# Will this change to a Trainium2 kernel pass its check?

The kernel runs 4 model parts in a row (aimv2, gmlpb, mamba370, rnnt) on the 8 cores of one Trainium2 chip. It is written with Tile and Bass and kept as a source tree under src/, which a build step joins into one file. The check builds it, runs it in the instruction-level simulator with the race detector on, and compares the outputs with a reference. The source before the change passes.

## The change

~~~diff
--- a/src/aimv2/attention.py
+++ b/src/aimv2/attention.py
@@ -1,43 +1,74 @@
-from src.aimv2.config import CHUNKS, E, PARTS, SCALE, T, TILES
+from src.aimv2.config import CHUNKS, E, SCALE, T, TILES
 from src.common.arena import BF16
 from src.common.env import ACT, ALU, AX
 from src.common.tokens import A, B0, C0
-def owner_view(mix, part, tile):
+HALF = TILES // 2
+def owner_view(mix, tile):
     t0 = 128 * tile
     n, col, t0 = (64, 0, t0) if t0 < B0 else (32, A, t0 - B0) if t0 < C0 else (64, 0, t0 - C0)
     return mix[:, t0 // n : (t0 + 128) // n, col : col + n]
-class Attention:
-    def __init__(self, env, qkv):
-        self.env, self.qkv, self.n = env, qkv, 0
-    def run(self, part, mix, banks):
-        for i in PARTS[part][1]:
-            self.block(i, owner_view(mix, part, i), *banks[self.n % len(banks)])
-            self.n += 1
-        return mix
-    def block(self, i, out, s_bank, t_bank):
-        env, nc, qkv, ident = self.env, self.env.nc, self.qkv, self.env.consts.ident
-        s = env.bank(s_bank, [128, 1536])
+class Block:
+    def __init__(self, env, qkv, mix, i, s_bank, t_banks):
+        self.env, self.qkv, self.i, self.out = env, qkv, i, owner_view(mix, i)
+        self.s_bank, self.t_banks = s_bank, t_banks
+    def scores(self):
+        env, nc, qkv = self.env, self.env.nc, self.qkv
+        self.s, st = env.bank(self.s_bank, [128, 1536]), env.tile("att_s")
+        self.top, self.bias, self.total, self.inv = (st[:, j : j + 1] for j in range(4))
         for t0, n in CHUNKS:
-            nc.tensor.matmul(s[:, t0 : t0 + n], qkv.qT[:, 128 * i : 128 * i + 128], qkv.kT[:, t0 : t0 + n], start=True, stop=True)
-        st = env.tile("att_s")
-        top, bias, total, inv = (st[:, j : j + 1] for j in range(4))
-        nc.vector.tensor_reduce(out=top, in_=s[:, :T], axis=AX.X, op=ALU.max)
-        nc.vector.tensor_scalar(out=bias, in0=top, scalar1=-SCALE, scalar2=None, op0=ALU.mult)
-        p, pt = env.tile("att_p"), env.tile("att_pt")
-        nc.scalar.activation(out=p[:], in_=s[:, :T], func=ACT.Exp, bias=bias, scale=SCALE, accum_out=total)
-        nc.vector.reciprocal(out=inv, in_=total)
-        half = TILES // 2
-        for h in range(2):
-            ps = env.bank(t_bank, [128, half, 128], BF16)
-            for j in range(half):
-                nc.tensor.transpose(out=ps[:, j, :], in_=p[:, 128 * (half * h + j) : 128 * (half * h + j + 1)], identity=ident[:])
-            (nc.scalar.copy if h == 0 else nc.vector.tensor_copy)(out=pt[:, half * h : half * h + half, :], in_=ps[:])
-        o = env.bank(s_bank + 2, [128, E])
+            nc.tensor.matmul(self.s[:, t0 : t0 + n], qkv.qT[:, 128 * self.i : 128 * self.i + 128], qkv.kT[:, t0 : t0 + n], start=True, stop=True)
+    def top_of_row(self):
+        nc = self.env.nc
+        nc.vector.tensor_reduce(out=self.top, in_=self.s[:, :T], axis=AX.X, op=ALU.max)
+        nc.vector.tensor_scalar(out=self.bias, in0=self.top, scalar1=-SCALE, scalar2=None, op0=ALU.mult)
+    def exp(self):
+        self.p, self.pt = self.env.tile("att_p"), self.env.tile("att_pt")
+        self.env.nc.scalar.activation(out=self.p[:], in_=self.s[:, :T], func=ACT.Exp, bias=self.bias, scale=SCALE, accum_out=self.total)
+    def turn(self, h):
+        nc, ps = self.env.nc, self.env.bank(self.t_banks[h], [128, HALF, 128], BF16)
+        for j in range(HALF):
+            nc.tensor.transpose(out=ps[:, j, :], in_=self.p[:, 128 * (HALF * h + j) : 128 * (HALF * h + j + 1)], identity=self.env.consts.ident[:])
+        (nc.vector.tensor_copy if h else nc.scalar.copy)(out=self.pt[:, HALF * h : HALF * h + HALF, :], in_=ps[:])
+    def values(self):
+        env, nc = self.env, self.env.nc
+        o, self.o = env.bank(self.s_bank + 2, [128, E]), env.tile("att_o")
         for j in range(TILES):
-            nc.tensor.matmul(o[:], pt[:, j, :], qkv.v[:, j, :], start=j == 0, stop=j == TILES - 1)
-        scaled = env.tile("att_o")
-        nc.vector.tensor_scalar(out=scaled[:], in0=o[:], scalar1=inv, scalar2=None, op0=ALU.mult)
-        ps = env.bank(t_bank, [128, 128], BF16)
-        nc.tensor.transpose(out=ps[:], in_=scaled[:], identity=ident[:])
-        nc.scalar.copy(out=out, in_=ps[:].rearrange("p (c n) -> p c n", c=out.shape[1]))
+            nc.tensor.matmul(o[:], self.pt[:, j, :], self.qkv.v[:, j, :], start=j == 0, stop=j == TILES - 1)
+        nc.vector.reciprocal(out=self.inv, in_=self.total)
+        nc.vector.tensor_scalar(out=self.o[:], in0=o[:], scalar1=self.inv, scalar2=None, op0=ALU.mult)
+    def emit(self):
+        ps = self.env.bank(self.t_banks[0], [128, 128], BF16)
+        self.env.nc.tensor.transpose(out=ps[:], in_=self.o[:], identity=self.env.consts.ident[:])
+        self.env.nc.scalar.copy(out=self.out, in_=ps[:].rearrange("p (c n) -> p c n", c=self.out.shape[1]))
+def pipelined(env, qkv, mix, tiles):
+    blocks = [Block(env, qkv, mix, i, 3 * (n % 2), (6, 7)) for n, i in enumerate(tiles)]
+    blocks[0].scores()
+    blocks[0].top_of_row()
+    for n, b in enumerate(blocks):
+        b.exp()
+        if n + 1 < len(blocks):
+            blocks[n + 1].scores()
+            blocks[n + 1].top_of_row()
+        if n:
+            blocks[n - 1].emit()
+        b.turn(0)
+        b.turn(1)
+        b.values()
+    blocks[-1].emit()
+def in_background(env, qkv, mix, tiles):
+    for i in tiles:
+        b = Block(env, qkv, mix, i, 4, (7, 7))
+        b.scores()
+        b.top_of_row()
+        yield
+        b.exp()
+        yield
+        b.turn(0)
+        yield
+        b.turn(1)
+        yield
+        b.values()
+        yield
+        b.emit()
+        yield
 
--- a/src/aimv2/mlp.py
+++ b/src/aimv2/mlp.py
@@ -1,13 +1,21 @@
 from src.aimv2.config import DK, GROUP, HT, LOADS
 from src.common.env import ACT, ALU
+from src.common.tables import EXP_TANH, use
 N = 96
+def silu_times(env, out, tmp, gate, up):
+    nc = env.nc
+    use(env, EXP_TANH)
+    nc.scalar.activation(out=tmp, in_=gate, func=ACT.Tanh, scale=0.5)
+    nc.vector.scalar_tensor_tensor(out=tmp, in0=tmp, scalar=1.0, in1=gate, op0=ALU.add, op1=ALU.mult)
+    nc.vector.scalar_tensor_tensor(out=out, in0=tmp, scalar=0.5, in1=up, op0=ALU.mult, op1=ALU.mult)
 class Mlp:
     def __init__(self, env):
         self.env, self.w, self.down = env, [], {}
-    def load_up(self):
+    def load_up(self, first, last):
         env = self.env
         src = [env.ins[f"aimv2_w_{n}"].rearrange("(k p) h -> p k h", p=128) for n in ("gate", "up")]
-        for i, (m0, n) in enumerate(LOADS):
+        for i in range(first, last):
+            m0, n = LOADS[i]
             w = env.tile(f"w_gu{i}")
             for j in range(2):
                 env.stream.load(w[:, j], src[j][:, :, 128 * m0 : 128 * (m0 + n)])
@@ -28,10 +36,10 @@
                     w, m = self.w[m0 + i]
                     for k in range(DK):
                         nc.tensor.matmul(ps[:, j, i, :], w[:, j, k, 128 * m : 128 * m + 128], h2[:, k, :], start=k == 0, stop=k == DK - 1)
-            act = env.tile("act_ab")
-            nc.scalar.activation(out=act[:], in_=ps[:, 0], func=ACT.Silu)
-            nc.vector.tensor_tensor(out=self.hid[:, m0 : m0 + GROUP, :], in0=act[:], in1=ps[:, 1], op=ALU.mult)
-            self.accumulate(acc, 0, range(m0, m0 + GROUP))
+            silu_times(env, self.hid[:, m0 : m0 + GROUP, :], env.tile("act_ab")[:], ps[:, 0], ps[:, 1])
+            if m0:
+                self.accumulate(acc, 0, range(m0 - GROUP, m0))
+        self.accumulate(acc, 0, range(HT - GROUP, HT))
         self.close(acc, 0)
         return self.y0T
     def accumulate(self, acc, half, tiles):
--- a/src/aimv2/mlp_tp.py
+++ b/src/aimv2/mlp_tp.py
@@ -1,7 +1,8 @@
 from concourse import bass
 from src.aimv2.config import DK, TP, TP_TILES
+from src.aimv2.mlp import silu_times
 from src.common.arena import BF16
-from src.common.env import ACT, ALU
+from src.common.env import ALU
 from src.common.exchange import exchange
 from src.common.tokens import C, CORES
 def mlp_tp(env, x2, h2):
@@ -20,8 +21,7 @@
             for k in range(DK):
                 nc.tensor.matmul(ps[j][:n], w[:, j, k, h0 : h0 + n], flat[:, :, k, :], start=k == 0, stop=k == DK - 1)
         act = env.tile("act_c")
-        nc.scalar.activation(out=act[:n], in_=ps[0][:n].rearrange("p r c -> p (r c)"), func=ACT.Silu)
-        nc.vector.tensor_tensor(out=hid[:n, m, :], in0=act[:n], in1=ps[1][:n].rearrange("p r c -> p (r c)"), op=ALU.mult)
+        silu_times(env, hid[:n, m, :], act[:n], *(p[:n].rearrange("p r c -> p (r c)") for p in ps))
     banks = env.banks([6, 7])
     for d in range(DK):
         ps = banks.tile([128, CORES, C])
--- a/src/aimv2/norm_in.py
+++ b/src/aimv2/norm_in.py
@@ -3,23 +3,30 @@
 from src.common.arena import BF16
 from src.common.env import ACT, ALU
 from src.common.norms import rsqrt
+from src.common.tables import LOG_EXP, use
 from src.common.tokens import A, B, B0, C, C0
 def norm_in(env, qkv):
     nc, x, banks = env.nc, env.ins["aimv2_x"], env.banks([0, 1])
+    tiles = [env.tile("x") for _ in range(TILES)]
     for i in range(TILES):
-        xt = env.tile("x")
-        env.stream.load(xt[:], x[128 * i : 128 * i + 128, :])
-        if i == 1:
-            qkv.load()
-        sq, rs, xn = env.tile("x_sq"), env.tile("x_rs"), env.tile("xn")
-        nc.scalar.activation(out=sq[:], in_=xt[:], func=ACT.Square, accum_out=rs[:])
+        env.stream.load(tiles[i][:], x[128 * i : 128 * i + 128, :])
+        if i in (1, 3, 5):
+            qkv.load("kvq"[i // 2])
+    use(env, LOG_EXP)
+    for i in range(0, TILES, 2):
+        sq, rs = env.tile("x_sq"), env.tile("x_rs")
+        for j in range(2):
+            nc.scalar.activation(out=sq[:], in_=tiles[i + j][:], func=ACT.Square, accum_out=rs[:, j : j + 1])
         rsqrt(env, rs[:], rs[:], 1.0 / D)
-        nc.vector.tensor_scalar(out=xn[:], in0=xt[:], scalar1=rs[:], scalar2=None, op0=ALU.mult)
-        ps = banks.tile([128, DK, 128], BF16)
-        for k in range(DK):
-            nc.tensor.transpose(out=ps[:, k, :], in_=xn[:, 128 * k : 128 * k + 128], identity=env.consts.ident[:])
-        nc.vector.tensor_copy(out=qkv.hT[:, :, 128 * i : 128 * i + 128], in_=ps[:])
-        qkv.after_tile(i)
+        xn = [env.tile("xn") for _ in range(2)]
+        for j in range(2):
+            nc.vector.tensor_scalar(out=xn[j][:], in0=tiles[i + j][:], scalar1=rs[:, j : j + 1], scalar2=None, op0=ALU.mult)
+        for j in range(2):
+            ps = banks.tile([128, DK, 128], BF16)
+            for k in range(DK):
+                nc.tensor.transpose(out=ps[:, k, :], in_=xn[j][:, 128 * k : 128 * k + 128], identity=env.consts.ident[:])
+            nc.vector.tensor_copy(out=qkv.hT[:, :, 128 * (i + j) : 128 * (i + j + 1)], in_=ps[:])
+        qkv.after_tile(i + 1)
 def own_x(env, part):
     nc, x, pid = env.nc, env.ins["aimv2_x"], env.pid
     rows = PARTS[part][0]
--- a/src/aimv2/plan.py
+++ b/src/aimv2/plan.py
@@ -3,10 +3,10 @@
 from src.common.arena import BF16, F32, Buf
 def bufs():
     b = {
-        "x": Buf([128, 1024], BF16, "a_norm", "a_norm", 4),
-        "xn": Buf([128, 1024], BF16, "a_norm", "a_norm", 3),
+        "x": Buf([128, 1024], BF16, "a_norm", "a_norm", 10),
+        "xn": Buf([128, 1024], BF16, "a_norm", "a_norm", 4),
         "x_sq": Buf([128, 1024], BF16, "a_norm", "a_norm", 2),
-        "x_rs": Buf([128, 1], F32, "a_norm", "a_norm", 4),
+        "x_rs": Buf([128, 2], F32, "a_norm", "a_norm", 4),
         "hT": Buf([128, DK, T], BF16, "a_norm", "a_att"),
         "w_qkv": Buf([128, 3, DK, E], BF16, "start", "a_att"),
         "qT": Buf([128, T], BF16, "a_qkv", "c_att"),
@@ -20,12 +20,12 @@
         "w_dn0": Buf([128, HT, 512], BF16, "a_att2", "a_mlp"),
         "w_dn1": Buf([128, HT, 512], BF16, "a_mlp", "a_rest"),
         "hid_ab": Buf([128, HT, 96], BF16, "a_mlp", "a_rest"),
-        "act_ab": Buf([128, 2, 96], BF16, "a_mlp", "a_mlp", 3),
+        "act_ab": Buf([128, 2, 96], F32, "a_mlp", "a_mlp", 3),
         "y0_ab": Buf([96, 1024], BF16, "a_rest", "g_out"),
         "w_guC": Buf([128, 2, DK, 352], BF16, "c_att", "c_up"),
         "w_dnC": Buf([128, 3, 1024], BF16, "c_att", "c_down"),
         "h2_c_all": Buf([128, DK, 512], BF16, "c_up", "c_up"),
-        "act_c": Buf([128, 512], BF16, "c_up", "c_up", 2),
+        "act_c": Buf([128, 512], F32, "c_up", "c_up", 2),
         "hid_c": Buf([128, 3, 512], BF16, "c_up", "c_down"),
         "part_c": Buf([128, 8, DK, 64], BF16, "c_down", "c_down"),
         "sums_c": Buf([128, 8, DK, 64], BF16, "c_down", "c_down"),
--- a/src/aimv2/qkv.py
+++ b/src/aimv2/qkv.py
@@ -6,18 +6,17 @@
         self.hT, self.w = env.tile("hT"), env.tile("w_qkv")
         self.qT, self.kT, self.v = (env.tile(n) for n in ("qT", "kT", "v"))
         self.banks = env.banks([2, 3, 4, 5])
-    def load(self):
-        env = self.env
-        for j, key in ((1, "k"), (2, "v"), (0, "q")):
-            env.stream.load(self.w[:, j], env.ins[f"aimv2_w_{key}"].rearrange("(k p) e -> p k e", p=128))
-            for k in range(DK):
-                env.nc.vector.tensor_scalar(out=self.w[:, j, k, :], in0=self.w[:, j, k, :], scalar1=self.vec.col("g_a", k), scalar2=None, op0=ALU.mult)
+    def load(self, key):
+        self.env.stream.load(self.w[:, "qkv".index(key)], self.env.ins[f"aimv2_w_{key}"].rearrange("(k p) e -> p k e", p=128))
+    def fold(self, j):
+        for k in range(DK):
+            self.env.nc.vector.tensor_scalar(out=self.w[:, j, k, :], in0=self.w[:, j, k, :], scalar1=self.vec.col("g_a", k), scalar2=None, op0=ALU.mult)
     def project(self, j, dst, t0, n):
         env, nc = self.env, self.env.nc
         ps = self.banks.tile([128, 512])
         for k in range(DK):
             nc.tensor.matmul(ps[:, :n], self.w[:, j, k, :], self.hT[:, k, t0 : t0 + n], start=k == 0, stop=k == DK - 1)
-        nc.scalar.copy(out=dst[:, t0 : t0 + n], in_=ps[:, :n])
+        nc.vector.tensor_copy(out=dst[:, t0 : t0 + n], in_=ps[:, :n])
     def value(self, tiles):
         nc, ps = self.env.nc, self.banks.tile([128, 4, E])
         for c, i in enumerate(tiles):
@@ -27,6 +26,9 @@
     def after_tile(self, i):
         for t0, n in CHUNKS:
             if 128 * (i + 1) == t0 + n:
+                if t0 == 0:
+                    for j in (1, 2, 0):
+                        self.fold(j)
                 self.project(1, self.kT, t0, n)
                 self.value(range(t0 // 128, (t0 + n) // 128))
                 if t0 < 768:
--- a/src/aimv2/stages.py
+++ b/src/aimv2/stages.py
@@ -1,5 +1,5 @@
-from src.aimv2.attention import Attention
-from src.aimv2.config import E
+from src.aimv2.attention import in_background, pipelined
+from src.aimv2.config import PARTS
 from src.aimv2.emit import emit
 from src.aimv2.mlp import Mlp
 from src.aimv2.mlp_tp import mlp_tp
@@ -14,31 +14,32 @@
         self.vec = Vectors(env, "aimv2", [("g_a", ins["aimv2_g_a"], 128), ("g_m", ins["aimv2_g_m"], 128)], 7)
     def critical(self):
         env = self.env
-        qkv = Qkv(env, self.vec)
+        self.qkv = qkv = Qkv(env, self.vec)
         norm_in(env, qkv)
-        self.w_o = env.tile("w_o")
-        self.mlp = Mlp(env)
-        self.mlp.load_up()
+        self.w_o, self.mlp, mix = env.tile("w_o"), Mlp(env), env.tile("mix_ab")
+        self.mlp.load_up(0, 2)
         self.xT = {p: own_x(env, p) for p in ("ab", "c")}
         env.stream.load(self.w_o[:], env.ins["aimv2_w_o"].rearrange("(k p) d -> p k d", p=128))
-        self.att = Attention(env, qkv)
-        mix = self.att.run("ab", env.tile("mix_ab"), [(0, 6), (3, 7)])
+        self.mlp.load_up(2, 6)
+        self.mlp.load_down(0)
+        pipelined(env, qkv, mix, PARTS["ab"][1])
+        got = env.tile("got_ab")
+        exchange(env, [(got[:], mix[:])], rearrange="R p S k -> S p R k")
         qkv.query_c()
-        self.mlp.load_down(0)
-        x2, h2 = self.after_attention("ab", mix, [0, 1], 2, None)
+        env.background.add(self.background())
+        env.background.step(6)
+        x2, h2 = oproj(env, "ab", self.w_o, got, self.xT["ab"], self.vec, [0, 1], 2)
         env.y0T = self.mlp.run(h2, x2)
-    def after_attention(self, part, mix, banks, rms_bank, stream):
-        env = self.env
-        got = env.tile(f"got_{part}")
-        exchange(env, [(got[:], mix[:])], stream, rearrange="R p S k -> S p R k")
-        return oproj(env, part, self.w_o, got, self.xT[part], self.vec, banks, rms_bank)
     def rest(self):
         self.mlp.load_down(1)
         y0T = self.mlp.finish()
         self.env.y0_rows = emit(self.env, "ab", y0T, 3)
     def background(self):
-        env = self.env
-        mix = self.att.run("c", env.tile("mix_c"), [(4, 7)])
-        x2, h2 = self.after_attention("c", mix, [4, 5], 6, "bg")
+        env, mix, got = self.env, self.env.tile("mix_c"), self.env.tile("got_c")
+        yield from in_background(env, self.qkv, mix, PARTS["c"][1])
+        exchange(env, [(got[:], mix[:])], "bg", rearrange="R p S k -> S p R k")
+        yield
+        x2, h2 = oproj(env, "c", self.w_o, got, self.xT["c"], self.vec, [4, 5], 6)
+        yield
         emit(env, "c", mlp_tp(env, x2, h2), 4)
 
--- /dev/null
+++ b/src/common/background.py
@@ -0,0 +1,18 @@
+class Background:
+    def __init__(self):
+        self.queue, self.done = [], 0
+    def add(self, gen):
+        self.queue.append(gen)
+    def step(self, n=1):
+        for _ in range(n):
+            while self.queue:
+                try:
+                    next(self.queue[0])
+                    self.done += 1
+                    break
+                except StopIteration:
+                    self.queue.pop(0)
+    def finish(self):
+        while self.queue:
+            self.step()
+
--- a/src/common/consts.py
+++ b/src/common/consts.py
@@ -7,14 +7,14 @@
     "ones": Buf([128, 128], BF16, "start", LAST),
     "tri": Buf([128, 512], BF16, "start", LAST),
     "causal": Buf([128, 128], F32, "start", LAST),
-    "half": Buf([128, 128], F32, "start", LAST),
+    "eps": Buf([128, 1], F32, "start", LAST),
 }
 class Consts:
     def __init__(self, env):
         nc = env.nc
         one = env.tile("one32")
-        self.half = env.tile("half")
-        nc.vector.memset(self.half[:], -0.5)
+        self.eps = env.tile("eps")
+        nc.vector.memset(self.eps[:], 1e-05)
         self.ident, self.ones, self.tri, self.causal = (env.tile(n) for n in ("ident", "ones", "tri", "causal"))
         nc.gpsimd.memset(one[:], 1.0)
         nc.gpsimd.affine_select(out=self.ident[:], in_=one[:, :128], pattern=[[-1, 128]], compare_op=ALU.is_equal, fill=0.0, base=0, channel_multiplier=1)
--- a/src/common/norms.py
+++ b/src/common/norms.py
@@ -1,10 +1,9 @@
 from src.common.env import ACT, ALU
-def log_exp_tables(env):
-    env.nc.scalar.preload_act_table_set("natural_log_exp_and_others")
+from src.common.tables import LOG_EXP, use
 def rsqrt(env, out, in_, scale):
-    nc, n = env.nc, in_.shape[-1]
-    nc.vector.tensor_scalar(out=out, in0=in_, scalar1=scale, scalar2=1e-05, op0=ALU.mult, op1=ALU.add)
-    nc.gpsimd.tensor_tensor(out=out, in0=out, in1=env.consts.half[: in_.shape[0], :n], op=ALU.pow)
+    use(env, LOG_EXP)
+    env.nc.scalar.activation(out=out, in_=in_, func=ACT.Ln, scale=scale, bias=env.consts.eps[: in_.shape[0], :])
+    env.nc.scalar.activation(out=out, in_=out, func=ACT.Exp, scale=-0.5)
 def rms_scale(env, ps, sq, rs, x, nk, size):
     nc = env.nc
     nc.scalar.activation(out=sq, in_=x, func=ACT.Square)
--- /dev/null
+++ b/src/common/tables.py
@@ -0,0 +1,7 @@
+LOG_EXP, EXP_TANH = "natural_log_exp_and_others", "exp_and_others"
+GELU, SILU, SIGMOID = "gelu_apprx_tanh_and_others", "silu_and_others", "sigmoid_and_others"
+def use(env, name):
+    if getattr(env, "act_table", None) != name:
+        env.act_table = name
+        env.nc.scalar.preload_act_table_set(name)
+
--- a/src/gmlpb/params.py
+++ b/src/gmlpb/params.py
@@ -42,7 +42,7 @@
             ps = env.bank(t % 2, [128, T], BF16)
             for s in range(TILES):
                 nc.tensor.transpose(out=ps[:, 128 * s : 128 * s + 128], in_=wp[:, s, 128 * t : 128 * t + 128], identity=env.consts.ident[:])
-            nc.any.tensor_copy(out=self.w_posT[:, t, :], in_=ps[:])
+            (nc.vector.tensor_copy if t % 2 else nc.scalar.copy)(out=self.w_posT[:, t, :], in_=ps[:])
     def outer(self):
         env = self.env
         self.w_out, self.b_out = env.tile("g_w_out"), env.tile("g_b_out")
--- a/src/gmlpb/project.py
+++ b/src/gmlpb/project.py
@@ -1,9 +1,11 @@
 from src.common.env import ACT
+from src.common.tables import GELU, use
 from src.common.tokens import A, B, B0, CORES
 from src.gmlpb.config import DK, MY, P, TILES
 def side_half(env, prm, h_all):
     nc, banks = env.nc, env.banks([0, 1, 2, 3])
     side, st = env.tile("g_side"), env.tile("g_st")
+    use(env, GELU)
     for t in range(TILES):
         ps = banks.tile([128, MY])
         for k in range(DK):
--- a/src/mamba370/conv.py
+++ b/src/mamba370/conv.py
@@ -1,7 +1,9 @@
 from src.common.env import ACT
+from src.common.tables import SILU, use
 from src.mamba370.config import T, TAPS
 def conv(env, prm, u):
     nc, banks = env.nc, env.banks([0, 1, 2, 3])
+    use(env, SILU)
     for c in (2, 3, 0, 1):
         ps = banks.tile([128, T])
         for j in range(TAPS):
--- a/src/mamba370/decay.py
+++ b/src/mamba370/decay.py
@@ -15,6 +15,6 @@
         ps = banks.tile([128, T])
         for a in range(TILES):
             nc.tensor.matmul(ps[:, 128 * a :], da[:, a, h : h + 1].to_broadcast([128, 128]), tri[:, : T - 128 * a], start=a == 0, stop=a == TILES - 1)
-        nc.any.tensor_copy(out=run_t[:, h, :], in_=ps[:])
+        (nc.vector.tensor_copy if h % 2 else nc.scalar.copy)(out=run_t[:, h, :], in_=ps[:])
     return run_t, run_r
 
--- a/src/mamba370/emit.py
+++ b/src/mamba370/emit.py
@@ -6,6 +6,6 @@
     nc, ps, y = env.nc, env.bank(0, [A, OUT // 128, 128], BF16), env.tile("y2")
     for d in range(OUT // 128):
         nc.tensor.transpose(out=ps[:, d, :], in_=y2T[:, d, :], identity=env.consts.ident[:])
-    nc.any.tensor_copy(out=y[:], in_=ps[:].rearrange("p k d -> p (k d)"))
+    nc.scalar.copy(out=y[:], in_=ps[:].rearrange("p k d -> p (k d)"))
     to_output(env, "y2", y, seq_rows(env.outs[2]))
 
--- a/src/mamba370/mix.py
+++ b/src/mamba370/mix.py
@@ -1,14 +1,16 @@
 from src.common.arena import BF16
 from src.common.env import ACT, ALU
+from src.common.tables import LOG_EXP, use
 from src.common.tokens import by_owner, seq_views
 from src.mamba370.config import E, MYH, T, TILES
 def mix_heads(env, prm, u, gate, dt, run_t, run_r):
     nc, ut = env.nc, u[:, :, 3:]
+    use(env, LOG_EXP)
     send, cb, vdt = (env.tile(f"m_{n}") for n in ("send", "cb", "vdt"))
     for b in range(TILES):
         ps, n = env.bank(2, [128, T]), T - 128 * b
         nc.tensor.matmul(ps[:, :n], ut[:, 2, 128 * b : 128 * b + 128], ut[:, 3, 128 * b :], start=True, stop=True)
-        nc.any.tensor_copy(out=cb[:, b, 128 * b :], in_=ps[:, :n])
+        (nc.vector.tensor_copy if b % 2 else nc.scalar.copy)(out=cb[:, b, 128 * b :], in_=ps[:, :n])
         ps = env.bank(3, [128, 2, 128], BF16)
         for c in range(2):
             nc.tensor.transpose(out=ps[:, c, :], in_=ut[:, c, 128 * b : 128 * b + 128], identity=env.consts.ident[:])
--- a/src/mamba370/project.py
+++ b/src/mamba370/project.py
@@ -1,4 +1,5 @@
 from src.common.env import ACT, ALU
+from src.common.tables import LOG_EXP, SILU, use
 from src.mamba370.config import COLS, DK, MYH, T, TILES
 def project(env, prm, h_all):
     nc, banks = env.nc, env.banks([0, 1, 2, 3])
@@ -16,6 +17,7 @@
         if c < 4:
             nc.vector.tensor_copy(out=u[:, c, 3:], in_=ps[:])
         else:
+            use(env, SILU)
             nc.scalar.activation(out=gate[:, c - 4, :], in_=ps[:], func=ACT.Silu)
     return u, gate, dt
 def softplus(env, out, in_, prm):
@@ -23,6 +25,7 @@
     x, e = env.tile("m_sp0"), env.tile("m_sp1")
     nc.vector.tensor_tensor(out=x[:], in0=in_, in1=prm.heads[:, 0:1, :].to_broadcast(shape), op=ALU.add)
     nc.vector.scalar_tensor_tensor(out=e[:], in0=x[:], scalar=-1.0, in1=x[:], op0=ALU.mult, op1=ALU.min)
+    use(env, LOG_EXP)
     nc.scalar.activation(out=e[:], in_=e[:], func=ACT.Exp)
     nc.scalar.activation(out=e[:], in_=e[:], func=ACT.Ln, bias=1.0)
     nc.vector.scalar_tensor_tensor(out=out, in0=x[:], scalar=0.0, in1=e[:], op0=ALU.max, op1=ALU.add)
--- a/src/rnnt/recur.py
+++ b/src/rnnt/recur.py
@@ -1,8 +1,10 @@
 from src.common.env import ACT, ALU
+from src.common.tables import SIGMOID, use
 from src.rnnt.config import DK, SEQS, STEPS
 def recur(env, prm, d):
     nc, trail = env.nc, env.tile("r_trail")
     state = env.tile("r_state")
+    use(env, SIGMOID)
     nc.vector.tensor_copy(out=state[:], in_=prm.h0T[:])
     for i in range(STEPS):
         prev = prm.h0T[:] if i == 0 else trail[:, :, i - 1, :]
--- a/src/schedule.py
+++ b/src/schedule.py
@@ -1,6 +1,8 @@
+from concourse import mybir
 from src.aimv2 import plan as aimv2_plan
 from src.aimv2.stages import Aimv2
 from src.common import consts
+from src.common.background import Background
 from src.common.env import Env
 from src.common.stream import Stream
 from src.gmlpb import plan as gmlpb_plan
@@ -9,6 +11,7 @@
 from src.mamba370.stages import Mamba
 from src.rnnt import plan as rnnt_plan
 from src.rnnt.stages import Rnnt
+E = mybir.EngineType
 STAGES = """start a_norm a_qkv a_att a_att2 a_oproj a_mlp g_w g_in a_rest m_w g_spat g_out m_in m_mix r_w m_out r_in m_emit
 r_rec r_mlp c_att c_oproj c_up c_down end""".split()
 def run(tc, ins, outs):
@@ -16,6 +19,9 @@
     with Env(tc, ins, outs, STAGES, bufs) as env:
         env.stream, env.consts = Stream(env), consts.Consts(env)
         aimv2, gmlpb, mamba, rnnt = Aimv2(env), Gmlpb(env), Mamba(env), Rnnt(env)
+        env.background = Background()
+        manual = tc.manual_schedule(engines={E.PE, E.Activation, E.DVE, E.SP})
+        manual.__enter__()
         aimv2.critical()
         gmlpb.load()
         gmlpb.enter()
@@ -31,5 +37,6 @@
         rnnt.recur()
         mamba.emit()
         rnnt.finish()
-        aimv2.background()
+        env.background.finish()
+        manual.__exit__(None, None, None)
 
~~~

## Review

The change puts the PE, Activation, DVE and SP engines under manual_schedule from aimv2.critical() to the end of the run and holds tiles longer in the aimv2 stages. What does src/common/arena.py say about tile placement?

~~~text
$ grep -rnE . src/common/arena.py
1:from dataclasses import dataclass
2:from math import prod
3:from concourse import mybir
4:BF16, F32 = mybir.dt.bfloat16, mybir.dt.float32
5:LIMIT, BANK = 206 * 1024, 2048
6:@dataclass
7:class Buf:
8:    shape: list
9:    dtype: object
10:    born: str
11:    dies: str
12:    slots: int = 1
13:    @property
14:    def bytes(self):
15:        size = prod(self.shape[1:]) * (2 if self.dtype == BF16 else 4)
16:        return (size + 31) // 32 * 32 * self.slots
17:def place(bufs, stages):
18:    at, done = {}, []
19:    for name, b in sorted(bufs.items(), key=lambda kv: (-kv[1].bytes, kv[0])):
20:        lo, hi = stages.index(b.born), stages.index(b.dies)
21:        assert lo <= hi, name
22:        off = 0
23:        for o, size, l, h in sorted(done):
24:            if l <= hi and lo <= h and o < off + b.bytes and off < o + size:
25:                off = o + size
26:        at[name] = off
27:        done.append((off, b.bytes, lo, hi))
28:    top = max(o + s for o, s, _, _ in done)
29:    assert top <= LIMIT, f"SBUF plan needs {top} of {LIMIT} bytes"
30:    return at
31:class Arena:
32:    def __init__(self, env, stages, bufs):
33:        self.bufs, self.at, self.count = bufs, place(bufs, stages), {}
34:        self.sbuf, self.psum = env.pool("arena"), env.psum_pool("banks")
35:    def tile(self, name, shape=None):
36:        b, n = self.bufs[name], self.count.get(name, 0)
37:        self.count[name] = n + 1
38:        off = self.at[name] + b.bytes // b.slots * (n % b.slots)
39:        return self.sbuf.tile(list(shape or b.shape), b.dtype, offset=off, name=f"{name}_{n}")
40:    def bank(self, i, shape, dtype=F32):
(48 lines in all)
~~~

Arena places each tile by the bytes, birth and death of its Buf entry. The change edits src/aimv2/plan.py for x, xn, x_rs, act_ab and act_c. Which tiles share the lifetimes, and which sizes are set?

~~~text
$ cat -n src/aimv2/plan.py | sed -n '1,51p'
1	from src.aimv2.config import DK, E, HEADS, HT, LOADS, PARTS, T, TILES
2	from src.common import vectors
3	from src.common.arena import BF16, F32, Buf
4	def bufs():
5	    b = {
6	        "x": Buf([128, 1024], BF16, "a_norm", "a_norm", 4),
7	        "xn": Buf([128, 1024], BF16, "a_norm", "a_norm", 3),
8	        "x_sq": Buf([128, 1024], BF16, "a_norm", "a_norm", 2),
9	        "x_rs": Buf([128, 1], F32, "a_norm", "a_norm", 4),
10	        "hT": Buf([128, DK, T], BF16, "a_norm", "a_att"),
11	        "w_qkv": Buf([128, 3, DK, E], BF16, "start", "a_att"),
12	        "qT": Buf([128, T], BF16, "a_qkv", "c_att"),
13	        "kT": Buf([128, T], BF16, "a_qkv", "c_att"),
14	        "v": Buf([128, TILES, E], BF16, "a_qkv", "c_att"),
15	        "att_p": Buf([128, T], BF16, "a_att", "c_att", 2),
16	        "att_pt": Buf([128, TILES, 128], BF16, "a_att", "c_att", 2),
17	        "att_s": Buf([128, 4], F32, "a_att", "c_att", 4),
18	        "att_o": Buf([128, E], BF16, "a_att", "c_att", 2),
19	        "w_o": Buf([128, HEADS, 1024], BF16, "a_norm", "c_oproj"),
20	        "w_dn0": Buf([128, HT, 512], BF16, "a_att2", "a_mlp"),
21	        "w_dn1": Buf([128, HT, 512], BF16, "a_mlp", "a_rest"),
22	        "hid_ab": Buf([128, HT, 96], BF16, "a_mlp", "a_rest"),
23	        "act_ab": Buf([128, 2, 96], BF16, "a_mlp", "a_mlp", 3),
24	        "y0_ab": Buf([96, 1024], BF16, "a_rest", "g_out"),
25	        "w_guC": Buf([128, 2, DK, 352], BF16, "c_att", "c_up"),
26	        "w_dnC": Buf([128, 3, 1024], BF16, "c_att", "c_down"),
27	        "h2_c_all": Buf([128, DK, 512], BF16, "c_up", "c_up"),
28	        "act_c": Buf([128, 512], BF16, "c_up", "c_up", 2),
29	        "hid_c": Buf([128, 3, 512], BF16, "c_up", "c_down"),
30	        "part_c": Buf([128, 8, DK, 64], BF16, "c_down", "c_down"),
31	        "sums_c": Buf([128, 8, DK, 64], BF16, "c_down", "c_down"),
32	        "y0_c": Buf([64, 1024], BF16, "c_down", "c_down"),
33	    }
34	    for i, (_, n) in enumerate(LOADS):
35	        b[f"w_gu{i}"] = Buf([128, 2, DK, 128 * n], BF16, "a_norm", "a_mlp")
36	    for part, att, o, up, end in (("ab", "a_att", "a_oproj", "a_mlp", "a_rest"), ("c", "c_att", "c_oproj", "c_up", "c_down")):
37	        n = PARTS[part][0]
38	        b |= {
39	            f"x_own_{part}": Buf([n, 1024], BF16, "a_qkv", "a_qkv"),
40	            f"xT_{part}": Buf([128, DK, n], BF16, "a_qkv", o),
41	            f"mix_{part}": Buf([128, HEADS, n], BF16, att, o),
42	            f"got_{part}": Buf([128, HEADS, n], BF16, o, o),
43	            f"x2_{part}": Buf([128, DK, n], F32, o, end),
44	            f"xg_{part}": Buf([128, DK, n], BF16, o, o),
45	            f"sq_{part}": Buf([128, DK, n], BF16, o, o),
46	            f"rs_{part}": Buf([128, n], F32, o, o),
47	            f"h2_{part}": Buf([128, DK, n], BF16, o, up),
48	            f"y0T_{part}": Buf([128, DK, n], BF16, up, end),
49	        }
50	    b["y0T_ab"].dies = "g_in"
51	    return b | vectors.bufs("aimv2", 16, "start", "c_oproj")
~~~

The change wraps most of src/schedule.py in a manual schedule. What is the order of STAGES and of the stage calls there?

~~~text
$ cat -n src/schedule.py | sed -n '1,34p'
1	from src.aimv2 import plan as aimv2_plan
2	from src.aimv2.stages import Aimv2
3	from src.common import consts
4	from src.common.env import Env
5	from src.common.stream import Stream
6	from src.gmlpb import plan as gmlpb_plan
7	from src.gmlpb.stages import Gmlpb
8	from src.mamba370 import plan as mamba_plan
9	from src.mamba370.stages import Mamba
10	from src.rnnt import plan as rnnt_plan
11	from src.rnnt.stages import Rnnt
12	STAGES = """start a_norm a_qkv a_att a_att2 a_oproj a_mlp g_w g_in a_rest m_w g_spat g_out m_in m_mix r_w m_out r_in m_emit
13	r_rec r_mlp c_att c_oproj c_up c_down end""".split()
14	def run(tc, ins, outs):
15	    bufs = consts.BUFS | aimv2_plan.bufs() | gmlpb_plan.bufs() | mamba_plan.bufs() | rnnt_plan.bufs()
16	    with Env(tc, ins, outs, STAGES, bufs) as env:
17	        env.stream, env.consts = Stream(env), consts.Consts(env)
18	        aimv2, gmlpb, mamba, rnnt = Aimv2(env), Gmlpb(env), Mamba(env), Rnnt(env)
19	        aimv2.critical()
20	        gmlpb.load()
21	        gmlpb.enter()
22	        aimv2.rest()
23	        mamba.load()
24	        gmlpb.spatial()
25	        gmlpb.finish()
26	        mamba.enter()
27	        mamba.mix()
28	        rnnt.load()
29	        mamba.finish()
30	        gmlpb.emit()
31	        rnnt.recur()
32	        mamba.emit()
33	        rnnt.finish()
34	        aimv2.background()
~~~

STAGES orders a_att before a_att2; in src/aimv2/plan.py hT and w_qkv die at a_att and w_dn0 is born at a_att2. mix_c is born at c_att and got_c at c_oproj, but both are now requested in critical. First hazards: bytes of w_dn0 against hT and w_qkv, and of mix_c and got_c against later tiles. The diff moves load_down(0) ahead of the ab attention; query_c stays behind that attention and now also follows the exchange. What does query_c in src/aimv2/qkv.py read?

~~~text
$ cat -n src/aimv2/qkv.py | sed -n '1,35p'
1	from src.aimv2.config import CHUNKS, DK, E, TILES
2	from src.common.env import ALU
3	class Qkv:
4	    def __init__(self, env, vec):
5	        self.env, self.vec = env, vec
6	        self.hT, self.w = env.tile("hT"), env.tile("w_qkv")
7	        self.qT, self.kT, self.v = (env.tile(n) for n in ("qT", "kT", "v"))
8	        self.banks = env.banks([2, 3, 4, 5])
9	    def load(self):
10	        env = self.env
11	        for j, key in ((1, "k"), (2, "v"), (0, "q")):
12	            env.stream.load(self.w[:, j], env.ins[f"aimv2_w_{key}"].rearrange("(k p) e -> p k e", p=128))
13	            for k in range(DK):
14	                env.nc.vector.tensor_scalar(out=self.w[:, j, k, :], in0=self.w[:, j, k, :], scalar1=self.vec.col("g_a", k), scalar2=None, op0=ALU.mult)
15	    def project(self, j, dst, t0, n):
16	        env, nc = self.env, self.env.nc
17	        ps = self.banks.tile([128, 512])
18	        for k in range(DK):
19	            nc.tensor.matmul(ps[:, :n], self.w[:, j, k, :], self.hT[:, k, t0 : t0 + n], start=k == 0, stop=k == DK - 1)
20	        nc.scalar.copy(out=dst[:, t0 : t0 + n], in_=ps[:, :n])
21	    def value(self, tiles):
22	        nc, ps = self.env.nc, self.banks.tile([128, 4, E])
23	        for c, i in enumerate(tiles):
24	            for k in range(DK):
25	                nc.tensor.matmul(ps[:, c, :], self.hT[:, k, 128 * i : 128 * i + 128], self.w[:, 2, k, :], start=k == 0, stop=k == DK - 1)
26	        nc.vector.tensor_copy(out=self.v[:, tiles[0] : tiles[-1] + 1, :], in_=ps[:, : len(tiles)])
27	    def after_tile(self, i):
28	        for t0, n in CHUNKS:
29	            if 128 * (i + 1) == t0 + n:
30	                self.project(1, self.kT, t0, n)
31	                self.value(range(t0 // 128, (t0 + n) // 128))
32	                if t0 < 768:
33	                    self.project(0, self.qT, t0, min(n, 768 - t0))
34	    def query_c(self):
35	        self.project(0, self.qT, 768, 512)
~~~

The size of w_dn0, hT and w_qkv depends on DK, T, E and HT. What values does src/aimv2/config.py give?

~~~text
$ grep -rnE . src/aimv2/config.py
1:from src.common.tokens import A, B, C
2:T, D, DK = 1280, 1024, 8
3:HEADS, E = 8, 128
4:HID, HT, TP = 2816, 22, 352
5:SCALE = 0.088388348
6:CHUNKS = [(0, 512), (512, 512), (1024, 256)]
7:TILES = T // 128
8:PARTS = {"ab": (A + B, range(0, 6)), "c": (C, range(6, 10))}
9:TP_TILES = [(0, 128), (128, 128), (256, 96)]
10:GROUP = 2
11:LOADS = [(0, 4), (4, 4), (8, 4), (12, 4), (16, 4), (20, 2)]
~~~

The meaning of the added block tc.manual_schedule is unknown so far. Where do the docs describe manual_schedule?

~~~text
$ grep -rnE manual_schedule docs
(library or docs, not printed)
~~~

The grep pointed to the Tile page docs/trainium-docs/programming-models/02-tile.md. Background allocates mix_c and got_c at its first step. What happens when a tile is placed by offset on the bytes of an older one?

~~~text
$ cat -n docs/trainium-docs/programming-models/02-tile.md | sed -n '44,72p'
(library or docs, not printed)
~~~

The question on manual order is answered by the same page at line 184. What does it refuse, and how do DMAs behave inside the region?

~~~text
$ cat -n docs/trainium-docs/programming-models/02-tile.md | sed -n '180,240p'
(library or docs, not printed)
~~~

The page allows tiles with offsets to overlap: the first write of such a tile is held back until older tiles that share its bytes are used no more. On an engine that a manual region orders, the build ends in a deadlock if an instruction requires a slot whose release comes only from something written later on that same engine, and a DMA counts for its starting engine. So the true placement decides, and the hazard on mix_c stands. Which sizes does src/common give?

~~~text
$ grep -rnE '^[A-Z_0-9, ]+ ?= |Buf\(|for .* in|def bufs' src/common
src/common/tokens.py:1:CORES = 8
src/common/tokens.py:2:A, B, C = 64, 32, 64
src/common/tokens.py:3:B0, C0 = CORES * A, CORES * (A + B)
src/common/tokens.py:4:SEQ = 60
src/common/tokens.py:15:    pairs = [(slice(6 * i, 6 * i + 6), out[48 * i : 48 * i + 48, :].rearrange("(c j) d -> j c d", j=6)) for i in range(10)]
src/common/arena.py:4:BF16, F32 = mybir.dt.bfloat16, mybir.dt.float32
src/common/arena.py:5:LIMIT, BANK = 206 * 1024, 2048
src/common/arena.py:19:    for name, b in sorted(bufs.items(), key=lambda kv: (-kv[1].bytes, kv[0])):
src/common/arena.py:23:        for o, size, l, h in sorted(done):
src/common/arena.py:28:    top = max(o + s for o, s, _, _ in done)
src/common/consts.py:3:LAST = "end"
src/common/consts.py:4:BUFS = {
src/common/consts.py:5:    "one32": Buf([128, 512], F32, "start", "start"),
src/common/consts.py:6:    "ident": Buf([128, 128], BF16, "start", LAST),
src/common/consts.py:7:    "ones": Buf([128, 128], BF16, "start", LAST),
src/common/consts.py:8:    "tri": Buf([128, 512], BF16, "start", LAST),
src/common/consts.py:9:    "causal": Buf([128, 128], F32, "start", LAST),
src/common/consts.py:10:    "half": Buf([128, 128], F32, "start", LAST),
src/common/consts.py:18:        self.ident, self.ones, self.tri, self.causal = (env.tile(n) for n in ("ident", "ones", "tri", "causal"))
src/common/vectors.py:2:def bufs(name, n, born, dies):
src/common/vectors.py:3:    return {f"{name}_rows": Buf([128, 128], BF16, born, born), f"{name}_cols": Buf([128, n], F32, born, dies)}
src/common/vectors.py:8:        for key, ap, chunk in parts:
src/common/vectors.py:14:        for key, ap, chunk in parts:
src/common/env.py:4:ALU, ACT, AX = mybir.AluOpType, mybir.ActivationFunctionType, mybir.AxisListType
src/common/exchange.py:3:GROUP = [list(range(CORES))]
src/common/exchange.py:5:    dsts = [d for d, _ in moves]
src/common/exchange.py:7:        inc = sum(cc.remote_dma_broadcast_einops(d, s, remote_sem=cc.sems[0], **pattern) for d, s in moves)
src/common/exchange.py:13:    for cut, out in moves:
src/common/shards.py:1:ALL = ("core_a", "core_b", "hbm")
src/common/norms.py:11:    for k in range(nk):
src/common/norms.py:17:    for k in range(nk):
~~~

First fit gives w_dn0 and hT offset 0. got_c lies at 11264 and mix_c at 12288 to 13312, inside w_dn0 (0 to 22528, alive to a_mlp). The page also says that a manual region refuses nc.any where it orders an engine on which that instruction could run. Which nc.any lines exist in src?

~~~text
$ grep -rnE 'nc\.any|\.any\.|pow|preload' src
src/common/norms.py:3:    env.nc.scalar.preload_act_table_set("natural_log_exp_and_others")
src/common/norms.py:7:    nc.gpsimd.tensor_tensor(out=out, in0=out, in1=env.consts.half[: in_.shape[0], :n], op=ALU.pow)
src/gmlpb/params.py:45:            nc.any.tensor_copy(out=self.w_posT[:, t, :], in_=ps[:])
src/mamba370/mix.py:11:        nc.any.tensor_copy(out=cb[:, b, 128 * b :], in_=ps[:, :n])
src/mamba370/decay.py:18:        nc.any.tensor_copy(out=run_t[:, h, :], in_=ps[:])
src/mamba370/emit.py:9:    nc.any.tensor_copy(out=y[:], in_=ps[:].rearrange("p k d -> p (k d)"))
~~~

All 4 nc.any lines in src are replaced by the change, so they are no refusal. The placement puts mix_c on the bytes of w_dn0. Where in src/aimv2/mlp.py is w_dn0 loaded, and which matmuls read it after the activation on the scalar engine?

~~~text
$ cat -n src/aimv2/mlp.py | sed -n '1,48p'
1	from src.aimv2.config import DK, GROUP, HT, LOADS
2	from src.common.env import ACT, ALU
3	N = 96
4	class Mlp:
5	    def __init__(self, env):
6	        self.env, self.w, self.down = env, [], {}
7	    def load_up(self):
8	        env = self.env
9	        src = [env.ins[f"aimv2_w_{n}"].rearrange("(k p) h -> p k h", p=128) for n in ("gate", "up")]
10	        for i, (m0, n) in enumerate(LOADS):
11	            w = env.tile(f"w_gu{i}")
12	            for j in range(2):
13	                env.stream.load(w[:, j], src[j][:, :, 128 * m0 : 128 * (m0 + n)])
14	            self.w += [(w, m) for m in range(n)]
15	    def load_down(self, half):
16	        w = self.down[half] = self.env.tile(f"w_dn{half}")
17	        src = self.env.ins["aimv2_w_down"].rearrange("(h p) d -> p h d", p=128)
18	        for h0 in range(0, HT, 11):
19	            self.env.stream.load(w[:, h0 : h0 + 11, :], src[:, h0 : h0 + 11, 512 * half : 512 * half + 512])
20	    def run(self, h2, x2):
21	        env, nc, banks = self.env, self.env.nc, self.env.banks([0, 1, 2])
22	        self.hid, self.y0T, self.x2 = env.tile("hid_ab"), env.tile("y0T_ab"), x2
23	        acc = env.bank(3, [128, 4, N])
24	        for m0 in range(0, HT, GROUP):
25	            ps = banks.tile([128, 2, GROUP, N])
26	            for j in range(2):
27	                for i in range(GROUP):
28	                    w, m = self.w[m0 + i]
29	                    for k in range(DK):
30	                        nc.tensor.matmul(ps[:, j, i, :], w[:, j, k, 128 * m : 128 * m + 128], h2[:, k, :], start=k == 0, stop=k == DK - 1)
31	            act = env.tile("act_ab")
32	            nc.scalar.activation(out=act[:], in_=ps[:, 0], func=ACT.Silu)
33	            nc.vector.tensor_tensor(out=self.hid[:, m0 : m0 + GROUP, :], in0=act[:], in1=ps[:, 1], op=ALU.mult)
34	            self.accumulate(acc, 0, range(m0, m0 + GROUP))
35	        self.close(acc, 0)
36	        return self.y0T
37	    def accumulate(self, acc, half, tiles):
38	        for m in tiles:
39	            for d in range(4):
40	                self.env.nc.tensor.matmul(acc[:, d, :], self.down[half][:, m, 128 * d : 128 * d + 128], self.hid[:, m, :], start=m == 0 and d == 0, stop=m == HT - 1 and d == 3)
41	    def close(self, acc, half):
42	        cut = slice(4 * half, 4 * half + 4)
43	        self.env.nc.vector.tensor_tensor(out=self.y0T[:, cut], in0=acc[:], in1=self.x2[:, cut], op=ALU.add)
44	    def finish(self):
45	        acc = self.env.bank(3, [128, 4, N])
46	        self.accumulate(acc, 1, range(HT))
47	        self.close(acc, 1)
48	        return self.y0T
~~~

accumulate at mlp.py 40 reads down[0] on PE. w_dn0 is filled through the stream. Which engine does src/common/stream.py name for loads, and can it wait for hT readers?

~~~text
$ grep -rnE . src/common/stream.py
1:class Stream:
2:    def __init__(self, env):
3:        self.env = env
4:    def load(self, dst, src):
5:        self.env.nc.sync.dma_start(out=dst, in_=src)
~~~

stream.py 5 loads on nc.sync. mix_c at 12288 to 13312 lies inside w_dn0, 0 to 22528, and step(6) writes it before mlp.run has read w_dn0. Does the check refuse the kernel with a cycle of waits?

## Verdict

1. The change orders PE, ACT, DVE and SP as written, loads w_dn0 before attention, and runs six background steps before mlp.run. Six yields take the first C tile through emit, whose scalar.copy writes mix_c.
2. w_dn0 (0-22528) covers hT (0-20480). Its nc.sync load waits for query_c's matmuls, which need no later SP work. No cycle was found here.
3. nc.any: the four uses in src are replaced.
4. mix_c: plan.py keeps it at c_att to c_oproj. First fit gives w_guC 0-11264, got_c 11264-12288 and mix_c 12288-13312, inside w_dn0, alive to a_mlp. Before, background ran last, after the users of those bytes.
5. Now the copy into mix_c must wait for the last use of w_dn0, the accumulate matmuls of mlp.run (mlp.py 40). They need hid, made from silu_times' Tanh on ACT, written after that copy. ACT order is fixed, so copy, matmul and Tanh wait in a circle.
6. Not opened: oproj.py, the gmlpb, mamba370 and rnnt stages. The cycle in step 5 weighs most: the build likely stops with a deadlock.

Forecast: deadlock.

## The check

~~~text
tile_stack_aimv2_gmlpb_mamba370_rnnt.py: 49 modules, 1301 lines
E   concourse.bass_interp.DeadlockException: Deadlock detected!
E   Tile mix_c_0_779 (needed by I-821, InstTensorCopy from src/aimv2/attention.py:42) is waiting for a slot of tag 'offset=12288 bytes=1024 bufs=1 align_bytes=32' of pool 'arena' (bufs=1); live tiles on the bytes of that tag's free slots: w_dn0_0_514.
E   If tiles on the same bytes must be live at the same time, give one of them other bytes, for example with offset= or a larger ring window.
Core 0 deadlocked waiting for tile slot mix_c_0_779 (space=SB, bytes=131072, tag=Some("offset=12288 bytes=1024 bufs=1 align_bytes=32_arena_95")) in I-821
(cores stuck: [0]; every core's waits and its program are in check.log)
1 failed
~~~

## Finding the cause

The check confirmed the deadlock: mix_c_0_779 at offset 12288 waits for w_dn0_0_514. The first plan to test is giving mix_c the life it now has. Does the check pass when mix_c is born at a_att, so that first fit keeps it off every tile alive from attention to c_oproj?

The scheduler names mix_c_0_779, 1024 bytes at offset 12288, needed by the scalar.copy of emit (attention.py 42), and w_dn0_0_514 as the live tile there. stages.py of the change calls load_down(0) first, then background.step(6), whose sixth step writes mix_c, and only then mlp.run, whose accumulate is the reader of w_dn0 on PE. The reads need hid, which needs the Tanh of silu_times on ACT, and manual_schedule in schedule.py keeps ACT in written order, with the copy ahead. So the copy waits for the matmuls and these wait for it. The plan still gives mix_c the life c_att to c_oproj, so place() may lay it on w_dn0. The line that set it off is env.background.step(6) in critical, which moved the write without moving the birth.

~~~diff
--- a/src/aimv2/plan.py
+++ b/src/aimv2/plan.py
@@ -48,5 +48,6 @@
             f"y0T_{part}": Buf([128, DK, n], BF16, up, end),
         }
     b["y0T_ab"].dies = "g_in"
+    b["mix_c"].born = "a_att"
     return b | vectors.bufs("aimv2", 16, "start", "c_oproj")
 
~~~

The kernel likely passes. mix_c then lies at 178688 or above, apart from w_dn0, and keeps its bytes until the exchange of part c. The placement of 1024-byte and smaller tiles shifts, and the top stays under 210944 bytes.

~~~text
tile_stack_aimv2_gmlpb_mamba370_rnnt.py: 49 modules, 1302 lines
Relative error of output 0 in the simulator: 3.553e-03
Relative error of output 1 in the simulator: 5.389e-03
Relative error of output 2 in the simulator: 7.112e-03
Relative error of output 3 in the simulator: 8.406e-03
1 passed
~~~

## Why

In the changed kernel, `env.background.step(6)` in `src/aimv2/stages.py` writes `mix_c` through the `scalar.copy` of `emit`, after `load_down(0)` fills `w_dn0` and before `mlp.run` reads it. `plan.py` still dated `mix_c` from `c_att`, so `place()` put it at offset 12288, on bytes of `w_dn0`. The copy waits for the matmuls of `accumulate`; these need `hid`, whose `Tanh` stands behind the copy on ACT, ordered by `manual_schedule`. Tile's scheduler stopped the build, naming `mix_c_0_779` and the live `w_dn0_0_514`. With only the birth of `mix_c` moved to `a_att`, the check passed; no run isolates the share of `manual_schedule`.

To carry away: the build stopped where `mix_c` lay on bytes of `w_dn0` and its copy stood on ACT ahead of work that the readers of `w_dn0` need, and the check passed where `mix_c` was written within its planned life.

Read before the verdict: src/aimv2/plan.py:1-51, src/schedule.py:1-34, src/aimv2/qkv.py:1-35, docs/trainium-docs/programming-models/02-tile.md:44-72, docs/trainium-docs/programming-models/02-tile.md:180-240, src/aimv2/mlp.py:1-48.
